# Will this change to a Trainium2 kernel pass its check?

The kernel runs 3 model parts in a row (sana, mpt1b, qwenmoe) on the 8 cores of one Trainium2 chip. It is written with Tile and Bass and kept as a source tree under src/, which a build step joins into one file. The check builds it, runs it in the instruction-level simulator with the race detector on, and compares the outputs with a reference. The source before the change passes.

## The change

~~~diff
--- a/src/common/exchange.py
+++ b/src/common/exchange.py
@@ -1,18 +1,21 @@
 from collections import deque
 from src.common.base import GROUPS
 DEPTH = 6
+TO_RANK0 = 6
 class Exchange:
     def __init__(self, kn, stack, sets, shared):
         self.kept = kn.kept
-        self.cc = stack.enter_context(kn.tc.collective(replica_groups=GROUPS, sems=sets + DEPTH + 1, shared_outs=shared))
-        self.free, self.ring = list(self.cc.sems[DEPTH + 1 :]), deque(self.cc.sems[:DEPTH])
+        self.cc = stack.enter_context(kn.tc.collective(replica_groups=GROUPS, sems=DEPTH + 1 + TO_RANK0 + sets, shared_outs=shared))
+        self.ring = deque(self.cc.sems[:DEPTH])
         self.direct = self.cc.sems[DEPTH]
+        self.to_rank0, self.landing = list(self.cc.sems[DEPTH + 1 :][:TO_RANK0]), deque(self.cc.sems[DEPTH + 1 + TO_RANK0 :])
         self.sets, self.leaving, self.on_direct = {}, deque(), None
         self.sent = kn.nc.gpsimd.remote_dma_broadcast_local_sem_inc
     def open(self, key):
         self.settle(DEPTH - 1)
-        one = self.sets[key] = {"landed": self.free.pop(0), "left": self.ring[0], "due": 0, "sources": []}
+        one = self.sets[key] = {"landed": self.landing[0], "left": self.ring[0], "due": 0, "sources": []}
         self.ring.rotate(-1)
+        self.landing.rotate(-1)
         self.leaving.append(one)
         return one
     def send(self, key, dst, src, pattern, sizes=None, spread="repeat"):
--- a/src/common/rank0.py
+++ b/src/common/rank0.py
@@ -8,7 +8,7 @@
 def send(kn, parts, buffers):
     ex = kn.ex
     ex.settle_direct()
-    landed = ex.free.pop(0)
+    landed = ex.to_rank0.pop(0)
     for arm in kn.tc.SwitchCoreId([mybir.EngineType.Pool], n=ARMS):
         rank = arm.logical % CORES
         peer, mask = get_cc_xor_peer_info(arm.logical, rank), engines(arm.logical - rank)
--- a/src/common/rows.py
+++ b/src/common/rows.py
@@ -14,14 +14,15 @@
             for a, b, cols in ((0, n, slice(0, n)),) if v.shape[0] == n else split.own(rank, n):
                 self.kn.nc.gpsimd.dma_start(out=self.raw[:, at + a : at + b], in_=v[cols].unsqueeze(0))
             at += n
-    def spread(self):
-        kn, at = self.kn, 0
+    def spread(self, which):
+        kn, ends = self.kn, [0]
         for dst, _ in self.wanted:
-            n = dst.shape[1]
-            ps = kn.psum("aux", [P, n], F32)
-            kn.nc.tensor.matmul(ps[:], lhsT=kn.const.ones[0:1, :].to_broadcast([1, P]), rhs=self.raw[:, at : at + n], start=True, stop=True)
+            ends.append(ends[-1] + dst.shape[1])
+        for i in which:
+            dst, (a, b) = self.wanted[i][0], ends[i : i + 2]
+            ps = kn.psum("aux", [P, b - a], F32)
+            kn.nc.tensor.matmul(ps[:], lhsT=kn.const.ones[0:1, :].to_broadcast([1, P]), rhs=self.raw[:, a:b], start=True, stop=True)
             kn.evac.copy(dst, ps[:], "act")
-            at += n
 class Padded:
     def __init__(self, kn, name, columns, count):
         self.tiles, self.turn = [kn.tile(f"{name}{i}", [P, ROW], BF16) for i in range(count)], 0
--- a/src/main.py
+++ b/src/main.py
@@ -7,7 +7,7 @@
 from src.common.pipeline import Pipeline
 from src.common.stream import Stream
 AXES = ("core_a", "core_b", "hbm")
-SETS = 45
+SETS = 20
 def input_shard_spec():
     cols, rows = (None, AXES), (AXES, None)
     spec = {f"{layer}_w_{w}": cols for layer in ("mpt1b", "qwenmoe") for w in "qkv"}
--- a/src/mpt1b/qkv.py
+++ b/src/mpt1b/qkv.py
@@ -25,13 +25,11 @@
         late_mean.without_mean(kn, t[:], accs[i][:], mean, kn["qkv_g"][:, i, :])
         kn.evac.scale(out, t[:], by, "act")
     return qk
-def sums(kn):
-    out, done = kn.keep("qkv_g", [P, 3, COLS], F32), []
-    for i, n in enumerate("qkv"):
-        done.append(late_mean.sums(kn, kn["m_g_a_col"], [P] * KT, [kn[f"mpt1b_{n}"][k] for k in range(KT)]))
-        if i:
-            late_mean.spread(kn, out[:, i - 1, :], done[i - 1], 0, "act")
-    late_mean.spread(kn, out[:, 2, :], done[2], 0, "act")
+def sums(kn, n):
+    return late_mean.sums(kn, kn["m_g_a_col"], [P] * KT, [kn[f"mpt1b_{n}"][k] for k in range(KT)])
+def spread_sums(kn, n, columns):
+    out = kn.kept.get("qkv_g") or kn.keep("qkv_g", [P, 3, COLS], F32)
+    late_mean.spread(kn, out[:, "qkv".index(n), :], columns, 0, "act")
 def turn_qk(kn, s, qk):
     ps = transpose.blocks(kn, qk, 4)
     qt = kn.keep("m_qt", [P, HEADS, P], BF16, slot=s)
--- a/src/qwenmoe/keys.py
+++ b/src/qwenmoe/keys.py
@@ -11,7 +11,8 @@
     keys = kn.ins["qwenmoe_k_past"][:, :, :, :].rearrange("b h (q j) e -> (b h q) j e", j=QUARTER)
     return piece(raw, (raw[:], keys[:, i * STEP : (i + 1) * STEP, :]))
 def turn(kn, i, engine=None):
-    raw, ps, engine = kn["k_raw", i], kn.psum("tp", [P, STEP, P], BF16), engine or ("act", "dve")[i % 2]
+    engine = engine or ("act", "dve")[i % 2]
+    raw, ps = kn["k_raw", i], kn.psum("tp" if engine == "act" else "aux", [P, STEP, P], BF16)
     for j in range(STEP):
         kn.nc.tensor.transpose(out=ps[:, j, :], in_=raw[:, j, :], identity=kn.const.ident[:])
     copy = kn.evac.copy(kn["key_t"][:, :, i * STEP : (i + 1) * STEP], ps[:].rearrange("e j p -> e p j"), engine)
--- a/src/qwenmoe/norm.py
+++ b/src/qwenmoe/norm.py
@@ -3,11 +3,12 @@
 from src.common.columns import send
 from src.qwenmoe.config import COLS, EPS, SEQS, TOKENS
 ROWS = 32
-def send_normal(kn):
-    y = kn["y1", 0]
+def normal(kn):
+    y, h = kn["y1", 0], kn.tile("q_rows", [P, COLS], BF16)
     norm.send_stats(kn, ("q_x", 0), y[:], TOKENS)
-    h = kn.tile("q_rows", [P, COLS], BF16)
     kn.nc.vector.tensor_tensor(out=h[0:ROWS, :], in0=y[0:ROWS, :], in1=kn["gains"][0:ROWS, 2, :], op=ALU.mult)
+    return h
+def send_normal(kn, h):
     ps = transpose.blocks(kn, h[0:ROWS, :], 2, rows=ROWS, ways=2)
     out = kn.tile("q_cols", [P, 2, SEQS], BF16)
     kn.evac.copy(out[:], ps[:, :, TOKENS], "dve")
--- a/src/qwenmoe/oproj.py
+++ b/src/qwenmoe/oproj.py
@@ -17,9 +17,11 @@
     return kn["g0"][:, 0, 0:16, :].rearrange("p k t -> p (k t)")
 def finish(kn):
     got, x, y = received(kn), rows(kn), scratch.view(kn, "rows")
-    for c in range(0, D, CHUNK):
-        acc, at = kn.psum("acc", [SEQS, CHUNK], F32), slice(c, c + CHUNK)
-        accumulate(kn, [kn.const.odd16[0:32], kn.const.sum16[:]], [(acc[:], [x[:, at], got[:, at]])])
-        kn.evac.copy(y[:, at], acc[:], ("dve", "act")[c // CHUNK % 2])
+    chunks = [(slice(c, c + CHUNK), kn.psum("acc", [SEQS, CHUNK], F32)) for c in range(0, D, CHUNK)]
+    for at, acc in chunks:
+        accumulate(kn, [kn.const.odd16[0:32]], [(acc[:], [x[:, at]])], last=False)
+    for i, (at, acc) in enumerate(chunks):
+        accumulate(kn, [kn.const.sum16[:]], [(acc[:], [got[:, at]])], first=False)
+        kn.evac.copy(y[:, at], acc[:], ("dve", "act")[i % 2])
     kn.nc.sync.dma_start(out=kn.outs[2][:, :], in_=y)
 
--- a/src/schedule.py
+++ b/src/schedule.py
@@ -44,32 +44,27 @@
     load(loads.output(kn))
     load(loads.up(kn))
     load(loads.down(kn))
-    rows.spread()
-    oproj.residual(kn)
     kn.stream.small(up.vector_loads(kn) + norms.gain_loads(kn) + attend.slope_loads(kn))
     for prepare in (state.prepare, down.prepare, keys.prepare, attend.prepare, kn.const.attention):
         prepare(kn)
     qkv.keys_values(kn, (2, 3), later)
-def sana(kn):
+    return rows
+def sana(kn, rows):
     mixes = {}
     qkv.prepare_rows(kn)
     qs = {0: qkv.queries(kn, 0)}
     state.collect(kn)
     kn.const.sequences(kn)
-    def mix_of(s):
-        mixes[s] = mix.mix(kn, s, qkv.turn_queries(kn, qs[s]))
-    def send_mix(s):
-        mix.send_mix(kn, s, mix.turn_mix(kn, mixes[s]))
-    qs[1] = qkv.queries(kn, 1)
-    mix_of(0)
-    qs[2] = qkv.queries(kn, 2)
-    send_mix(0)
-    mix_of(1)
-    mix_of(2)
-    send_mix(1)
-    qs[3] = qkv.queries(kn, 3)
-    send_mix(2)
-    mix_of(3)
+    rows.spread(range(0, 2))
+    oproj.residual(kn)
+    for s in range(1, 4):
+        qs[s] = qkv.queries(kn, s)
+        if s > 1:
+            mix.send_mix(kn, s - 2, mix.turn_mix(kn, mixes[s - 2]))
+        rows.spread(range(s + 1, s + 2))
+        mixes[s - 1] = mix.mix(kn, s - 1, qkv.turn_queries(kn, qs[s - 1]))
+    mix.send_mix(kn, 2, mix.turn_mix(kn, mixes[2]))
+    mixes[3] = mix.mix(kn, 3, qkv.turn_queries(kn, qs[3]))
     weights = mpt_loads.qkv(kn, step=8)
     kn.stream.load(weights[:3])
     kn.stream.hold("q", 3)
@@ -91,15 +86,19 @@
         if s:
             up.send_hidden(kn, s - 1, h)
         h = hidden
+    columns = {"q": mpt_qkv.sums(kn, "q")}
     up.send_hidden(kn, 2, h)
+    columns["k"] = mpt_qkv.sums(kn, "k")
     for s in range(3):
         down.down(kn, s)
         if s:
             norms.send_first(kn, s - 1, h)
         h = norms.first(kn, s)
         down.send_stats(kn, s)
+    columns["v"] = mpt_qkv.sums(kn, "v")
     norms.send_first(kn, 2, h)
-    mpt_qkv.sums(kn)
+    for n, c in columns.items():
+        mpt_qkv.spread_sums(kn, n, c)
     return last
 def mpt1b(kn, last):
     mpt_qkv.prepare(kn)
@@ -148,7 +147,6 @@
     kn.stream.load(q_loads.qkv(kn), limit=2048)
     mpt_mlp.turn_hidden(kn, 0, hs[0])
     mpt_mlp.down(kn, 0)
-    down.down(kn, 3)
     mpt_mlp.turn_hidden(kn, 1, hs[1])
     kn.ex.settle(1)
     for i in range(3):
@@ -157,13 +155,15 @@
     kn.stream.load(q_loads.values(kn))
     mpt_mlp.down(kn, 1)
     out.reduce(kn, 0)
-    q_norm.send_normal(kn)
+    h = q_norm.normal(kn)
+    q_qkv.prepare(kn)
+    down.down(kn, 3)
+    q_norm.send_normal(kn, h)
 def last(kn):
     hidden = mpt_mlp.up(kn, 2)
     for i in range(3, 6):
         keys.turn(kn, i)
     kn.stream.load((keys.load(kn, i) for i in range(6, 8)), limit=2048)
-    q_qkv.prepare(kn)
     products = q_qkv.project(kn)
     kn.stream.load(q_loads.output(kn), limit=4096)
     q_qkv.scale(kn, *products)
@@ -172,10 +172,10 @@
     q_qkv.rotate(kn)
     mpt_mlp.turn_hidden(kn, 2, hidden)
     q_attend.columns(kn)
+    out.reduce(kn, 1)
+    scores = q_attend.rows(kn)
     down.send_rows(kn, (3,))
     out.send_rows(kn, (0,))
-    out.reduce(kn, 1)
-    scores = q_attend.rows(kn)
     q_attend.softmax(kn, scores)
     out.send_rows(kn, (1,))
     mpt_mlp.down(kn, 2)
@@ -191,8 +191,7 @@
     q_oproj.finish(kn)
 def run(kn):
     with kn.tc.manual_schedule():
-        head(kn)
-        mpt1b(kn, sana(kn))
+        mpt1b(kn, sana(kn, head(kn)))
         last(kn)
         kn.ex.settle_direct()
         kn.ex.settle()
~~~

## Review

The diff replaces the one-use list ex.free by a rotating deque ex.landing and cuts SETS from 45 to 20, so landed semaphores are now reused. This look asks, from the hunk in src/common/exchange.py, who increments and waits on the landed semaphores, and with what counts.

~~~text
$ cat -n src/common/exchange.py | sed -n '1,80p'
1	from collections import deque
2	from src.common.base import GROUPS
3	DEPTH = 6
4	class Exchange:
5	    def __init__(self, kn, stack, sets, shared):
6	        self.kept = kn.kept
7	        self.cc = stack.enter_context(kn.tc.collective(replica_groups=GROUPS, sems=sets + DEPTH + 1, shared_outs=shared))
8	        self.free, self.ring = list(self.cc.sems[DEPTH + 1 :]), deque(self.cc.sems[:DEPTH])
9	        self.direct = self.cc.sems[DEPTH]
10	        self.sets, self.leaving, self.on_direct = {}, deque(), None
11	        self.sent = kn.nc.gpsimd.remote_dma_broadcast_local_sem_inc
12	    def open(self, key):
13	        self.settle(DEPTH - 1)
14	        one = self.sets[key] = {"landed": self.free.pop(0), "left": self.ring[0], "due": 0, "sources": []}
15	        self.ring.rotate(-1)
16	        self.leaving.append(one)
17	        return one
18	    def send(self, key, dst, src, pattern, sizes=None, spread="repeat"):
19	        one = self.sets.get(key) or self.open(key)
20	        one["due"] += self.cc.remote_dma_broadcast_einops(
21	            dst, src, remote_sem=one["landed"], local_sem=one["left"], sizes=sizes, **{spread: pattern}
22	        )
23	        one["sources"].append(src)
24	    def arrived(self, key, buffers):
25	        mark = self.cc.wait_inc(self.sets[key]["landed"], self.sets[key]["due"], acquire=buffers)
26	        self.kept["event", "arrived", *key] = mark
27	    def settle_direct(self):
28	        if self.on_direct:
29	            n, sources = self.on_direct
30	            self.cc.wait_inc(self.direct, n, acquire_for_writing=sources, block_collective=True)
31	            self.on_direct = None
32	    def settle(self, leave=0):
33	        while len(self.leaving) > leave:
34	            one = self.leaving.popleft()
35	            n = self.sent * len(one["sources"])
36	            self.cc.wait_inc(one["left"], n, acquire_for_writing=one["sources"], block_collective=True)
~~~

Lines 12 to 26 show that open takes a landed semaphore and send adds to due; nothing there checks that the previous key on a semaphore was awaited. From the src/schedule.py hunks, this look asks what stands around the moved rows.spread.

~~~text
$ cat -n src/schedule.py | sed -n '24,103p'
24	    kn.const = Constants(kn)
25	    ln1.prepare(kn)
26	    rows = OwnRows(kn, [oproj.bias_row(kn), up.gain_row(kn), *norms.gain_rows(kn)])
27	    kn.keep("keep_last", [P, 1], F32)
28	    for rank in arms.ranks(kn, mybir.EngineType.Pool):
29	        mix.prepare(kn, rank)
30	        rows.load(rank)
31	    ln1.moments(kn, 0)
32	    ln1.on_act(kn, 1, 0)
33	    vectors.turn(kn, "ln1_vec", kn["vec_rows"])
34	    xs = [ln1.normal(kn, 0)]
35	    ln1.on_act(kn, 1, 1)
36	    xs.append(ln1.normal(kn, 1))
37	    ln1.bias_rows(kn)
38	    qkv.prepare(kn)
39	    later = []
40	    def more(s):
41	        ln1.moments(kn, s)
42	        later.append(ln1.normal(kn, s))
43	    qkv.keys_values(kn, (0, 1), xs, True, [lambda: more(2), lambda: more(3)])
44	    load(loads.output(kn))
45	    load(loads.up(kn))
46	    load(loads.down(kn))
47	    rows.spread()
48	    oproj.residual(kn)
49	    kn.stream.small(up.vector_loads(kn) + norms.gain_loads(kn) + attend.slope_loads(kn))
50	    for prepare in (state.prepare, down.prepare, keys.prepare, attend.prepare, kn.const.attention):
51	        prepare(kn)
52	    qkv.keys_values(kn, (2, 3), later)
53	def sana(kn):
54	    mixes = {}
55	    qkv.prepare_rows(kn)
56	    qs = {0: qkv.queries(kn, 0)}
57	    state.collect(kn)
58	    kn.const.sequences(kn)
59	    def mix_of(s):
60	        mixes[s] = mix.mix(kn, s, qkv.turn_queries(kn, qs[s]))
61	    def send_mix(s):
62	        mix.send_mix(kn, s, mix.turn_mix(kn, mixes[s]))
63	    qs[1] = qkv.queries(kn, 1)
64	    mix_of(0)
65	    qs[2] = qkv.queries(kn, 2)
66	    send_mix(0)
67	    mix_of(1)
68	    mix_of(2)
69	    send_mix(1)
70	    qs[3] = qkv.queries(kn, 3)
71	    send_mix(2)
72	    mix_of(3)
73	    weights = mpt_loads.qkv(kn, step=8)
74	    kn.stream.load(weights[:3])
75	    kn.stream.hold("q", 3)
76	    kn.stream.load(weights[3:])
77	    h = None
78	    for s in range(3):
79	        oproj.project_out(kn, s)
80	        if s:
81	            up.send_normal(kn, s - 1, h)
82	        else:
83	            last = mix.turn_mix(kn, mixes[3], "mix3")
84	        h = up.scaled(kn, s)
85	        oproj.send_stats(kn, s)
86	    columns = up.sums(kn)
87	    up.send_normal(kn, 2, h)
88	    up.spread_sums(kn, columns)
89	    for s in range(3):
90	        hidden = up.up(kn, s)
91	        if s:
92	            up.send_hidden(kn, s - 1, h)
93	        h = hidden
94	    up.send_hidden(kn, 2, h)
95	    for s in range(3):
96	        down.down(kn, s)
97	        if s:
98	            norms.send_first(kn, s - 1, h)
99	        h = norms.first(kn, s)
100	        down.send_stats(kn, s)
101	    norms.send_first(kn, 2, h)
102	    mpt_qkv.sums(kn)
103	    return last
~~~

The exchange file did not show the order of the keys. This look, from the later hunks of src/schedule.py, asks where the sends of the MPT and Qwen phases stand and what surrounds the moved down.down(kn, 3), q_norm.normal and q_qkv.prepare.

~~~text
$ cat -n src/schedule.py | sed -n '104,183p'
104	def mpt1b(kn, last):
105	    mpt_qkv.prepare(kn)
106	    mpt_oproj.prepare(kn)
107	    accs, ps = {0: mpt_qkv.begin(kn, 0)}, {}
108	    kn.stream.hold("arrived", "h1", 2)
109	    kn.stream.load(mpt_loads.output(kn) + mpt_loads.up(kn), limit=4096)
110	    qk = {0: mpt_qkv.finish(kn, 0, accs[0])}
111	    attend.slope_rows(kn)
112	    accs[1] = mpt_qkv.begin(kn, 1)
113	    def attend_to(s):
114	        mpt_qkv.turn_qk(kn, s, qk[s])
115	        ps[s] = [attend.scores(kn, s, h) for h in range(2)]
116	    attend_to(0)
117	    qk[1] = mpt_qkv.finish(kn, 1, accs[1])
118	    accs[2] = mpt_qkv.begin(kn, 2)
119	    attend.send_mix(kn, 0, ps[0])
120	    mix.send_mix(kn, 3, last)
121	    attend_to(1)
122	    qk[2] = mpt_qkv.finish(kn, 2, accs[2])
123	    attend.send_mix(kn, 1, ps[1])
124	    attend_to(2)
125	    mpt_oproj.project(kn, 0)
126	    attend.send_mix(kn, 2, ps[2])
127	    norms.send_second(kn, 0)
128	    oproj.project_out(kn, 3)
129	    mpt_oproj.project(kn, 1)
130	    columns = mpt_mlp.sums(kn, 0)
131	    norms.send_second(kn, 1)
132	    mpt_mlp.spread_sums(kn, 0, columns)
133	    columns = mpt_mlp.sums(kn, 1)
134	    up.send_normal(kn, 3, up.scaled(kn, 3))
135	    oproj.send_stats(kn, 3)
136	    mpt_mlp.spread_sums(kn, 1, columns)
137	    hs = {0: mpt_mlp.up(kn, 0)}
138	    mpt_oproj.project(kn, 2)
139	    hidden = up.up(kn, 3)
140	    norms.send_second(kn, 2)
141	    hs[1] = mpt_mlp.up(kn, 1)
142	    up.send_hidden(kn, 3, hidden)
143	    down.send_rows(kn, range(3))
144	    kn.stream.hold("m_up", 0)
145	    kn.stream.load(sum(mpt_loads.down(kn), []), limit=4096)
146	    kn.stream.load((keys.load(kn, i) for i in range(3)), limit=2048)
147	    kn.stream.load(q_loads.small(kn))
148	    kn.stream.load(q_loads.qkv(kn), limit=2048)
149	    mpt_mlp.turn_hidden(kn, 0, hs[0])
150	    mpt_mlp.down(kn, 0)
151	    down.down(kn, 3)
152	    mpt_mlp.turn_hidden(kn, 1, hs[1])
153	    kn.ex.settle(1)
154	    for i in range(3):
155	        keys.turn(kn, i)
156	    kn.stream.load((keys.load(kn, i) for i in range(3, 6)), limit=2048)
157	    kn.stream.load(q_loads.values(kn))
158	    mpt_mlp.down(kn, 1)
159	    out.reduce(kn, 0)
160	    q_norm.send_normal(kn)
161	def last(kn):
162	    hidden = mpt_mlp.up(kn, 2)
163	    for i in range(3, 6):
164	        keys.turn(kn, i)
165	    kn.stream.load((keys.load(kn, i) for i in range(6, 8)), limit=2048)
166	    q_qkv.prepare(kn)
167	    products = q_qkv.project(kn)
168	    kn.stream.load(q_loads.output(kn), limit=4096)
169	    q_qkv.scale(kn, *products)
170	    for i in range(6, keys.CHUNKS):
171	        keys.turn(kn, i, "act")
172	    q_qkv.rotate(kn)
173	    mpt_mlp.turn_hidden(kn, 2, hidden)
174	    q_attend.columns(kn)
175	    down.send_rows(kn, (3,))
176	    out.send_rows(kn, (0,))
177	    out.reduce(kn, 1)
178	    scores = q_attend.rows(kn)
179	    q_attend.softmax(kn, scores)
180	    out.send_rows(kn, (1,))
181	    mpt_mlp.down(kn, 2)
182	    q_attend.values(kn)
183	    q_oproj.project(kn)
~~~

The schedule shows that down.down(kn, 3) leaves line 151 for a place after out.reduce(kn, 0), that rows.spread leaves line 47, and that two row sends move past q_attend.rows. These lines did not list the keys, so this grep asks which keys are sent and awaited, and which code takes the to-rank-0 semaphores.

~~~text
$ grep -rnE 'ex\.|arrived\(|\bsend\(|send_stats\(|rank0|\barrive|sets\[|\.free\b|wanted|SETS' src
src/mpt1b/mlp.py:36:        kn.ex.settle(2)
src/mpt1b/mlp.py:44:    kn.ex.send(("part", s), got, part[:].rearrange("p (r c) -> p r c", c=COLS), "R p S c -> S p R c", spread="rearrange")
src/mpt1b/mlp.py:45:    kn.ex.arrived(("part", s), [got])
src/mpt1b/attend.py:40:    send(kn, ("m_mix", s), kn["g0"][:, s], mix)
src/mpt1b/out.py:1:from src.common import rank0
src/mpt1b/out.py:23:    rank0.send(kn, parts, done)
src/mpt1b/norms.py:19:    send(kn, (to, s), kn["g1"][:, s], turn(kn, h, "m_cols", 2, "act", ways=2), spread=16)
src/mpt1b/oproj.py:14:    norm.send_stats(kn, ("m_x2", s), x2)
src/main.py:10:SETS = 45
src/main.py:29:        kn.ex = Exchange(kn, stack, SETS, [kn[t][:] for t in ("g0", "g1", "stats", "q_ht")] + [kn[t][:, :] for t in ("y0", "y1_rows")])
src/qwenmoe/norm.py:8:    norm.send_stats(kn, ("q_x", 0), y[:], TOKENS)
src/qwenmoe/norm.py:14:    send(kn, ("q_h", 0), kn["q_ht"], out, spread=16)
src/qwenmoe/oproj.py:1:from src.common import rank0
src/qwenmoe/oproj.py:15:    rank0.send(kn, [(lambda r: got[SEQS * r : SEQS * (r + 1), :], part)], [got])
src/sana/down.py:1:from src.common import norm, rank0
src/sana/down.py:12:def send_stats(kn, s):
src/sana/down.py:13:    norm.send_stats(kn, ("x3", s), kn["x3"][:, s, 0:256])
src/sana/down.py:21:    rank0.send(kn, parts, done)
src/sana/mix.py:24:    send(kn, ("mix", s), kn["g0"][:, s], cols, spread=16)
src/sana/up.py:33:    send(kn, ("h2", s), kn["g1"][:, s], turn(kn, h, "cols", 3, "act", ways=2), tail=TAIL, spread=16)
src/sana/up.py:42:    send(kn, ("hid", s), kn["g0"][:, s], turn(kn, h[:, 0:COLS], "cols", 4, "dve", ways=4), spread=HID_P // 8)
src/sana/oproj.py:20:def send_stats(kn, s):
src/sana/oproj.py:21:    norm.send_stats(kn, ("x2", s), kn["res", s][:])
src/schedule.py:85:        oproj.send_stats(kn, s)
src/schedule.py:100:        down.send_stats(kn, s)
src/schedule.py:108:    kn.stream.hold("arrived", "h1", 2)
src/schedule.py:135:    oproj.send_stats(kn, 3)
src/schedule.py:153:    kn.ex.settle(1)
src/schedule.py:197:        kn.ex.settle_direct()
src/schedule.py:198:        kn.ex.settle()
src/common/norm.py:2:def send_stats(kn, key, x, rows=slice(0, P)):
src/common/norm.py:7:    kn.ex.send(key, dst, st[rows, :], "R p c -> S p R c")
src/common/norm.py:8:    kn.ex.arrived(key, [dst])
src/common/rank0.py:8:def send(kn, parts, buffers):
src/common/rank0.py:10:    ex.settle_direct()
src/common/rank0.py:11:    landed = ex.free.pop(0)
src/common/rank0.py:16:            ex.cc.remote_dma(
src/common/rank0.py:17:                dst(rank), src, remote_sem=landed, local_sem=ex.direct,
src/common/rank0.py:22:            ex.cc.wait_inc(landed, CORES * sent, acquire=buffers)
src/common/rank0.py:23:    ex.on_direct = sent, [src for _, src in parts]
(56 lines in all)
~~~

The schedule named the moved calls but gave no placement of their tiles. This grep asks, from the tile names in the hunks (qkv_g, q_rows, raw, y1), where the memory plans place them and which tiles stand beside or over them.

~~~text
$ grep -rnE 'qkv_g|q_rows|own_rows|"raw|"y1"|y1|"gains"|k_raw|key_t|"aux"|class .*Plan|def plan|plan import' src
src/mpt1b/plan.py:7:    "m_x2": ("c", 0, 1), "y1": ("b", 9728, 3), "m_rows": ("kt", 4096, 2), "m_cols": ("kt", 0, 7),
src/mpt1b/plan.py:10:    "qkv_g": ("a", 1024, 1), "m_free": ("a", 4096, 2), "gains": ("d", 1152, 1),
src/mpt1b/attend.py:20:    sc = kn.psum("aux", [P, n], F32)
src/mpt1b/qkv.py:25:        late_mean.without_mean(kn, t[:], accs[i][:], mean, kn["qkv_g"][:, i, :])
src/mpt1b/qkv.py:29:    out, done = kn.keep("qkv_g", [P, 3, COLS], F32), []
src/mpt1b/out.py:7:    acc, got = kn.psum("aux", [P, COLS], F32), received(kn, s)
src/mpt1b/out.py:10:    y = kn.keep("y1", [P, COLS], BF16, slot=s)
src/mpt1b/out.py:17:        y, to = kn["y1", s], kn["y1_rows"][s * P : (s + 1) * P, :]
src/mpt1b/out.py:26:    kn.nc.sync.dma_start(out=kn.outs[1][at, :], in_=kn["y1_rows"][at, :], cond=kn.pid < 1)
src/mpt1b/norms.py:6:    g = kn.keep("gains", [P, 3, COLS], BF16)
src/mpt1b/norms.py:16:    late_mean.scaled(kn, h[:], x, shift(kn, key, s), kn["gains"][:, gain, :])
src/main.py:27:        for name, out in (("y0", outs[0]), ("y1_rows", outs[1])):
src/main.py:29:        kn.ex = Exchange(kn, stack, SETS, [kn[t][:] for t in ("g0", "g1", "stats", "q_ht")] + [kn[t][:, :] for t in ("y0", "y1_rows")])
src/qwenmoe/norm.py:7:    y = kn["y1", 0]
src/qwenmoe/norm.py:9:    h = kn.tile("q_rows", [P, COLS], BF16)
src/qwenmoe/norm.py:10:    kn.nc.vector.tensor_tensor(out=h[0:ROWS, :], in0=y[0:ROWS, :], in1=kn["gains"][0:ROWS, 2, :], op=ALU.mult)
src/qwenmoe/plan.py:4:    "key_t": ("kt", 0, 1), "k_raw": ("a", 2048, 3), "values": ("r2", 16384, 1), "q_ht": ("st", 2112, 1),
src/qwenmoe/plan.py:5:    "q_rows": ("c", 6720, 1), "q_cols": ("c", 7744, 1), "swap": ("d", 0, 1), "q_vec": ("d", 256, 1), "q_vec_rows": ("d", 288, 1), "q_p": ("con", 1984, 1), "sum_tmp": ("con", 768, 1),
src/qwenmoe/attend.py:15:    pe, sc = kn.nc.tensor, kn.psum("aux", [PAIRS, PAST + 1], F32)
src/qwenmoe/attend.py:34:    ps, new = kn.psum("tp", [P, 2, PAIRS], BF16), kn.psum("aux", [P, PAIRS], F32)
src/qwenmoe/qkv.py:23:    r, two, by = norm.scale(kn), scratch.view(kn, "scale2"), kn.psum("aux", [P, SEQS], F32)
src/qwenmoe/qkv.py:38:    dve, vec, two, ps = kn.nc.vector, kn["q_vec"], scratch.view(kn, "split"), kn.psum("aux", [P, 2 * HEADS * SEQS], F32)
src/qwenmoe/keys.py:8:    kn.keep("key_t", [P, P, QUARTER], BF16)
src/qwenmoe/keys.py:10:    raw = kn.keep("k_raw", [P, STEP, E], BF16, slot=i)
src/qwenmoe/keys.py:14:    raw, ps, engine = kn["k_raw", i], kn.psum("tp", [P, STEP, P], BF16), engine or ("act", "dve")[i % 2]
src/qwenmoe/keys.py:17:    copy = kn.evac.copy(kn["key_t"][:, :, i * STEP : (i + 1) * STEP], ps[:].rearrange("e j p -> e p j"), engine)
src/qwenmoe/keys.py:23:    return kn["key_t"][:, 4 * pair : 4 * pair + 4, :].rearrange("e q j -> e (q j)")
src/sana/mix.py:6:    ps = kn.psum("aux", [P, HW + 16], F32)
src/sana/state.py:8:    ps = kn.psum("aux", [P, 3, 132], F32)
src/sana/plan.py:10:    "mix3": ("a", 0, 1), "own_rows": ("a", 4096, 1), "keep_last": ("b", 8672, 1), "sana_g_m": ("d", 0, 1), "gb_m_col": ("con", 3712, 1),
src/common/rows.py:9:        self.raw = kn.tile("own_rows", [1, sum(dst.shape[1] for dst, _ in wanted)], BF16)
src/common/rows.py:21:            ps = kn.psum("aux", [P, n], F32)
src/common/late_mean.py:11:    ps, out = kn.psum("aux", shape, F32), kn.tile("sum_cols", [P, 2, *shape[1:]], BF16)
src/common/late_mean.py:25:    ps = kn.psum("aux", list(out.shape), F32)
src/memory.py:1:from src.mpt1b.plan import PLACES as MPT1B
src/memory.py:2:from src.qwenmoe.plan import PLACES as QWENMOE
src/memory.py:3:from src.sana.plan import PLACES as SANA
src/memory.py:28:BANKS = {"acc": (0, 4), "tp": (4, 2), "aux": (6, 2)}
~~~

The greps showed 31 or more keys sent against 20 landing semaphores, own_rows at a 4096, qkv_g at a 1024, q_rows at c 6720 and swap, q_vec at d. Hazards opened: reuse of landed counts; own_rows overwritten before its later spreads; q_rows or q_vec over tiles of down.down(kn, 3); PSUM ring orders. This look, from own_rows in src/sana/plan.py, asks who shares region a, b, c and d.

~~~text
$ cat -n src/sana/plan.py | sed -n '1,30p'
1	W = 280 * 18 * 2
2	QKV = 288 * 18 * 2
3	PLACES = {
4	    "sana_wk": ("r1", 0, 1), "sana_wv": ("r1", QKV, 1), "sana_wq": ("r1", 2 * QKV, 1),
5	    "sana_wo": ("r2", 0, 1), "sana_wup": ("r2", W, 1), "sana_wdown": ("r2", 2 * W, 1),
6	    "sana_k": ("b", 0, 1), "sana_v": ("b", 2304, 1), "cols": ("kt", 8832, 7),
7	    "sana_qt": ("b", 5120, 2), "state": ("b", 6656, 1), "key_sum": ("b", 7424, 1), "den": ("b", 7456, 2), "scaled": ("kt", 7680, 1),
8	    "xn": ("r3", 0, 4), "res": ("c", 0, 1), "x3": ("c", 4480, 1),
9	    "rows0": ("c", 6720, 1), "rows1": ("c", 7488, 1), "rows2": ("c", 8256, 1), "rows3": ("c", 9024, 1), "rows4": ("c", 9792, 1),
10	    "mix3": ("a", 0, 1), "own_rows": ("a", 4096, 1), "keep_last": ("b", 8672, 1), "sana_g_m": ("d", 0, 1), "gb_m_col": ("con", 3712, 1),
11	    "ln1_mv": ("kt", 16000, 1), "ln1_sum": ("con", 1568, 3), "ln1_square": ("kt", 8832, 1), "sana_mv": ("kt", 16032, 4), "up_g": ("kt", 5120, 1), "up_b": ("kt", 6240, 1), "b_o": ("kt", 2240, 1),
12	}
~~~

This look, from the imports at src/memory.py:1-3 and BANKS at line 28, asks which tiles take which bytes.

~~~text
$ cat -n src/memory.py | sed -n '1,80p'
1	from src.mpt1b.plan import PLACES as MPT1B
2	from src.qwenmoe.plan import PLACES as QWENMOE
3	from src.sana.plan import PLACES as SANA
4	REGIONS = {
5	    "g0": 20480,
6	    "g1": 20480,
7	    "x": 17920,
8	    "kt": 16384,
9	    "st": 2624,
10	    "r1": 32768,
11	    "r2": 32768,
12	    "r3": 24576,
13	    "r4": 8192,
14	    "con": 3904,
15	    "a": 8192,
16	    "b": 11264,
17	    "c": 10560,
18	    "d": 2688,
19	}
20	COMMON = {
21	    "g0": ("g0", 0, 1), "g1": ("g1", 0, 1), "x": ("x", 0, 1), "stats": ("st", 0, 1),
22	    "ident": ("con", 0, 1), "block": ("con", 256, 1), "causal": ("con", 512, 1),
23	    "vec_rows": ("con", 768, 1), "ln1_vec": ("con", 1024, 1), "ln_stats": ("con", 1184, 2),
24	    "sum16": ("con", 1440, 1), "odd16": ("con", 1472, 1), "ones": ("con", 1504, 1), "half": ("con", 1536, 1),
25	    "sum_cols": ("con", 1664, 3), "stat_out": ("d", 896, 8), "mean_var": ("con", 1760, 4), "rstd": ("con", 1888, 2),
26	}
27	PLACES = COMMON | SANA | MPT1B | QWENMOE
28	BANKS = {"acc": (0, 4), "tp": (4, 2), "aux": (6, 2)}
~~~

This look, from q_rows and q_vec in src/qwenmoe/plan.py:4-5, asks for the places of the Qwen tiles which q_norm.normal and q_qkv.prepare now write ahead of down.down(kn, 3).

~~~text
$ cat -n src/qwenmoe/plan.py | sed -n '1,20p'
1	ROWS = 16 * 256 * 2
2	PLACES = {
3	    "qwenmoe_q": ("r3", 0, 1), "qwenmoe_k": ("r3", ROWS, 1), "qwenmoe_v": ("r3", 2 * ROWS, 1), "q_wo": ("r1", 0, 1),
4	    "key_t": ("kt", 0, 1), "k_raw": ("a", 2048, 3), "values": ("r2", 16384, 1), "q_ht": ("st", 2112, 1),
5	    "q_rows": ("c", 6720, 1), "q_cols": ("c", 7744, 1), "swap": ("d", 0, 1), "q_vec": ("d", 256, 1), "q_vec_rows": ("d", 288, 1), "q_p": ("con", 1984, 1), "sum_tmp": ("con", 768, 1),
6	}
~~~

The Qwen plan puts q_rows at c 6720, which is also where the Sana plan puts rows0, with rows1 at c 7488 around q_cols at c 7744. The moved q_norm.normal now writes q_rows before down.down(kn, 3). This look, from that moved call, asks which tiles down.down reads and writes.

~~~text
$ cat -n src/sana/down.py | sed -n '1,30p'
1	from src.common import norm, rank0
2	from src.common.base import ALU, BF16, P
3	from src.sana.config import COLS, HID_KT, HID_P, SLOTS
4	from src.sana.project import project
5	def prepare(kn):
6	    kn.keep("x3", [P, 4, COLS], BF16)
7	    kn.nc.gpsimd.memset(kn["g0"][96:P, :, HID_KT - 1, :], 1.0)
8	def down(kn, s):
9	    acc = project(kn, "down", kn["g0"], kn["sana_wdown"], s, [HID_P] * (HID_KT - 1) + [HID_P + 1])
10	    x3 = kn["x3"][:, s, :]
11	    kn.nc.vector.tensor_tensor(out=x3, in0=kn["res", s][:], in1=acc[:], op=ALU.add)
12	def send_stats(kn, s):
13	    norm.send_stats(kn, ("x3", s), kn["x3"][:, s, 0:256])
14	def send_rows(kn, slots):
15	    parts, done = [], []
16	    for s in slots:
17	        rows, x3 = kn["y0"][SLOTS[s] : SLOTS[s] + P, :], kn["x3"][:, s, :]
18	        parts.append((lambda r, rows=rows: rows[:, 256 * r : 256 * r + 256], x3[:, 0:256]))
19	        parts.append((lambda r, rows=rows: rows[:, 2048 + 24 * r : 2072 + 24 * r], x3[:, 256:COLS]))
20	        done.append(rows)
21	    rank0.send(kn, parts, done)
22	def store(kn, s):
23	    at = slice(SLOTS[s], SLOTS[s] + P)
24	    kn.nc.sync.dma_start(out=kn.outs[0][at, :], in_=kn["y0"][at, :], cond=kn.pid < 1)
~~~

The hunks did not show who owns rows0 to rows4 or what q_qkv.prepare writes. This grep asks for the code lines that make or read the row tiles, and for the tiles which q_qkv.prepare and the small loads make.

~~~text
$ grep -rnE 'rows[0-9{]|OwnRows|def (gain|bias)_row|def gain_rows|\"swap\"|\"q_vec|sana_g_m|\"b_o\"|\"up_g\"|\.row\(|m_free|mix3|def prepare|"x3"|raw\[' src
src/mpt1b/plan.py:10:    "qkv_g": ("a", 1024, 1), "m_free": ("a", 4096, 2), "gains": ("d", 1152, 1),
src/mpt1b/attend.py:10:def prepare(kn):
src/mpt1b/qkv.py:6:def prepare(kn):
src/mpt1b/qkv.py:19:    mean, r = norms.moments(kn, "x3", s)
src/mpt1b/qkv.py:24:        t = kn.tile("m_free", [P, COLS], F32)
src/mpt1b/norms.py:5:def gain_rows(kn):
src/mpt1b/norms.py:13:    return (kn["sana_mv", ("x2", s)] if key == "x3" else kn["late_mv", ("x3", s)])[:, 0:1]
src/mpt1b/norms.py:21:    return scaled(kn, "x3", s, kn["x3"][:, s, 0:COLS], 0)
src/mpt1b/oproj.py:5:def prepare(kn):
src/mpt1b/oproj.py:13:    kn.nc.vector.tensor_tensor(out=x2, in0=kn["x3"][:, s, 0:COLS], in1=acc[:], op=ALU.add)
src/qwenmoe/plan.py:5:    "q_rows": ("c", 6720, 1), "q_cols": ("c", 7744, 1), "swap": ("d", 0, 1), "q_vec": ("d", 256, 1), "q_vec_rows": ("d", 288, 1), "q_p": ("con", 1984, 1), "sum_tmp": ("con", 768, 1),
src/qwenmoe/loads.py:17:    raw, half = kn.keep("q_vec_rows", [8, P], BF16), E // 2
src/qwenmoe/loads.py:18:    out = [(raw[2 * i : 2 * i + 2, :], kn.ins[f"qwenmoe_b_{n}"][:].rearrange("(h e) -> h e", e=E)) for i, n in enumerate("qkv")]
src/qwenmoe/loads.py:20:        out += [(raw[row : row + 1, at : at + half], kn.ins[f"qwenmoe_{n}"][:, :]) for at in (0, half)]
src/qwenmoe/qkv.py:6:def prepare(kn):
src/qwenmoe/qkv.py:7:    swap, half, ident = kn.keep("swap", [P, P], BF16), E // 2, kn.const.ident
src/qwenmoe/qkv.py:10:    vectors.turn(kn, "q_vec", kn["q_vec_rows"])
src/qwenmoe/qkv.py:11:    sin = kn["q_vec"][0:half, SIN : SIN + 1]
src/qwenmoe/qkv.py:33:    dve.tensor_tensor(out=out, in0=out, in1=kn["q_vec"][:, 0 : 3 * HEADS].unsqueeze(2).to_broadcast(shape), op=ALU.add)
src/qwenmoe/qkv.py:38:    dve, vec, two, ps = kn.nc.vector, kn["q_vec"], scratch.view(kn, "split"), kn.psum("aux", [P, 2 * HEADS * SEQS], F32)
src/qwenmoe/qkv.py:40:        kn.nc.tensor.matmul(ps[:], lhsT=kn["swap"][:], rhs=two[:, i, :], start=i == 0, stop=i == 1)
src/qwenmoe/keys.py:7:def prepare(kn):
src/qwenmoe/keys.py:12:    return piece(raw, (raw[:], keys[:, i * STEP : (i + 1) * STEP, :]))
src/qwenmoe/keys.py:16:        kn.nc.tensor.transpose(out=ps[:, j, :], in_=raw[:, j, :], identity=kn.const.ident[:])
src/sana/down.py:5:def prepare(kn):
src/sana/down.py:6:    kn.keep("x3", [P, 4, COLS], BF16)
src/sana/down.py:10:    x3 = kn["x3"][:, s, :]
src/sana/down.py:13:    norm.send_stats(kn, ("x3", s), kn["x3"][:, s, 0:256])
src/sana/down.py:17:        rows, x3 = kn["y0"][SLOTS[s] : SLOTS[s] + P, :], kn["x3"][:, s, :]
src/sana/mix.py:25:def prepare(kn, rank):
src/sana/state.py:3:def prepare(kn):
src/sana/plan.py:8:    "xn": ("r3", 0, 4), "res": ("c", 0, 1), "x3": ("c", 4480, 1),
src/sana/plan.py:9:    "rows0": ("c", 6720, 1), "rows1": ("c", 7488, 1), "rows2": ("c", 8256, 1), "rows3": ("c", 9024, 1), "rows4": ("c", 9792, 1),
src/sana/plan.py:10:    "mix3": ("a", 0, 1), "own_rows": ("a", 4096, 1), "keep_last": ("b", 8672, 1), "sana_g_m": ("d", 0, 1), "gb_m_col": ("con", 3712, 1),
src/sana/plan.py:11:    "ln1_mv": ("kt", 16000, 1), "ln1_sum": ("con", 1568, 3), "ln1_square": ("kt", 8832, 1), "sana_mv": ("kt", 16032, 4), "up_g": ("kt", 5120, 1), "up_b": ("kt", 6240, 1), "b_o": ("kt", 2240, 1),
src/sana/up.py:7:def gain_row(kn):
src/sana/up.py:8:    g = kn.keep("sana_g_m", [P, COLS], BF16)
src/sana/up.py:9:    return g[:], kn.ins["sana_g_m"]
src/sana/up.py:30:    late_mean.scaled(kn, h[:, 0:COLS], kn["res", s][:], shift(kn, s), kn["sana_g_m"][:])
src/sana/up.py:37:    late_mean.without_mean(kn, t[:], acc[:], mean, kn["up_g"][:])
(56 lines in all)
~~~

src/sana/down.py:8-11 shows that down.down reads sana_wdown, g0 and res and writes x3; q_rows at c 6720 is none of these names. sana_wdown lies in r2 at 2W = 20160 and values in r2 at 16384, while line 157 now queues q_loads.values ahead of down.down(kn, 3). This look asks how long values is and what its load is split into.

~~~text
$ cat -n src/qwenmoe/loads.py | sed -n '1,40p'
1	from src.common.base import BF16, P
2	from src.common.split import k_major
3	from src.common.stream import Weights
4	from src.mpt1b import loads as mpt_loads
5	from src.qwenmoe.config import D, E, HEADS, PAIRS
6	def qkv(kn):
7	    return mpt_loads.qkv(kn, "qwenmoe", 4)
8	def output(kn):
9	    src = k_major(kn.ins["qwenmoe_w_o"][:, :])
10	    return Weights(kn, "q_wo", (0, 1, 2), D).pieces(lambda a, b, t: [(t[:], src[:, a:b, :])])
11	def values(kn, step=4):
12	    t = kn.keep("values", [P, PAIRS, 2, E], BF16)
13	    view = t[:].rearrange("p (b h) j e -> p b h j e", h=HEADS)
14	    src = kn.ins["qwenmoe_v_past"][:, :, :, :].rearrange("b h (p j) e -> p b h j e", j=2)
15	    return [(t, [(view[:, b : b + step], src[:, b : b + step]) for b in range(0, PAIRS // HEADS, step)])]
16	def small(kn):
17	    raw, half = kn.keep("q_vec_rows", [8, P], BF16), E // 2
18	    out = [(raw[2 * i : 2 * i + 2, :], kn.ins[f"qwenmoe_b_{n}"][:].rearrange("(h e) -> h e", e=E)) for i, n in enumerate("qkv")]
19	    for row, n in ((6, "cos"), (7, "sin")):
20	        out += [(raw[row : row + 1, at : at + half], kn.ins[f"qwenmoe_{n}"][:, :]) for at in (0, half)]
21	    return [(raw, out)]
~~~

Line 12 gives values the shape [P, PAIRS, 2, E] in BF16 from r2 16384, kept at the moment line 157 builds the load. This grep asks, from kn.keep there, how keep claims bytes, what a later kn[name] returns, and what PAIRS and E are, which decides the overlap with sana_wdown.

~~~text
$ grep -rnE 'def (keep|tile|psum|__getitem__|place|claim)|kept\b|PLACES\[|release|live|alloc|overlap|tile_from|^(PAIRS|HEADS|E|SEQS)\b|PAIRS.*=.*SEQS|manual_schedule|pool\(|\.tile\(name|at_offset' src
src/mpt1b/config.py:3:HEADS, E = 2, 128
src/mpt1b/mlp.py:23:            kn.kept["event", "m_up", s] = last
src/mpt1b/qkv.py:11:    kn.kept["event", "m_begin", s] = multiply(kn, s, accs, range(KT // 2))
src/mpt1b/qkv.py:18:    kn.kept["event", "m_qkv", s] = multiply(kn, s, accs, range(KT // 2, KT))
src/mpt1b/oproj.py:7:        kn.kept["m_x2", s] = kn.arena.tile("m_x2", [P, COLS], F32, part=s, at=4 * 280 * s)
src/mpt1b/oproj.py:11:    kn.kept["event", "m_o", s] = accumulate(kn, [kn["g0"][:, s, k, :] for k in range(KT)], [(acc[:], [w[k] for k in range(KT)])])
src/main.py:17:def tile_stack_sana_mpt1b_qwenmoe_kernel(tc, ins, outs):
src/main.py:24:            kn.kept["x", s] = kn.arena.tile("x", [P, 2240], BF16, part=s, at=4480 * s)
src/main.py:28:            kn.kept[name] = kn.nc.dram_tensor(name, list(out.shape), BF16)
src/qwenmoe/config.py:3:SEQS = 16
src/qwenmoe/config.py:4:HEADS, E = 2, 128
src/qwenmoe/config.py:7:PAIRS = SEQS * HEADS
src/qwenmoe/keys.py:18:    before = kn.kept.get(("key_copy", i - 1))
src/qwenmoe/keys.py:21:    kn.kept["key_copy", i] = copy, engine
src/sana/config.py:5:HEADS, E = 9, 32
src/sana/project.py:6:    kn.kept["event", name, s] = accumulate(kn, [buf[0:n, s, k, :] for k, n in enumerate(rows)], [(acc[:], [w[k][0:n] for k, n in enumerate(rows)])])
src/sana/qkv.py:11:    kn.kept["rows"] = Padded(kn, "rows", COLS, 5)
src/sana/qkv.py:45:    kn.kept["event", "q", s] = accumulate(kn, operands(kn, s, ks), [(pq[:], weights(kn, "q", ks))])
src/sana/oproj.py:11:        kn.kept["res", s] = kn.arena.tile("res", [P, COLS], F32, part=s, at=4 * COLS * s)
src/schedule.py:193:    with kn.tc.manual_schedule():
src/common/arena.py:10:        self.sbuf = stack.enter_context(tc.sbuf_pool(name="arena", bufs=1))
src/common/arena.py:11:        self.bank = stack.enter_context(tc.tile_pool(name="banks", bufs=1, space=bass.MemoryType.PSUM))
src/common/arena.py:12:    def tile(self, name, shape, dtype, part=None, at=0):
src/common/arena.py:19:    def psum(self, tag, shape, dtype):
src/common/stream.py:11:        self.ring = [kn.tc.alloc_semaphore(f"stream{i}") for i in range(RING)]
src/common/stream.py:36:            self.tiles.append(kn.arena.tile(name, [P, b - a, columns], BF16, part=i, at=a * columns * 2))
src/common/stream.py:37:        kn.kept[name] = self
src/common/stream.py:38:    def __getitem__(self, k):
src/common/consts.py:8:            t = kn.tile(name, shape, BF16)
src/common/consts.py:30:            t = kn.tile(name, shape, BF16)
src/common/columns.py:21:    out = kn.tile(name, list(ps.shape), BF16)
src/common/exchange.py:6:        self.kept = kn.kept
src/common/exchange.py:26:        self.kept["event", "arrived", *key] = mark
src/common/pipeline.py:5:        self.full, self.act, self.dve = (kn.tc.alloc_semaphore(f"pipeline_{n}") for n in ("full", "act", "dve"))
src/common/kernel.py:8:        self.kept = {}
src/common/kernel.py:11:    def keep(self, name, shape, dtype, slot=None):
src/common/kernel.py:12:        t = self.kept[name if slot is None else (name, slot)] = self.tile(name, shape, dtype)
src/common/kernel.py:16:    def __getitem__(self, name):
src/common/kernel.py:17:        return self.kept[name]
src/build.py:181:    def place(name):
~~~

The grep gave SEQS = 16, HEADS, E = 2, 128 and PAIRS = SEQS * HEADS, so values takes 32 * 2 * 128 * 2 = 16384 bytes, r2 16384 to 32768, over sana_wdown from 20160. It showed arena.tile and sbuf_pool, but not how a displaced tile is released. The run is to answer: does the late reader of sana_wdown give a deadlock or a bad read?

## Verdict

1. The change moves down.down(kn, 3) from src/schedule.py:151 to after out.reduce(kn, 0), past kn.stream.load(q_loads.values(kn)) at line 157.
2. src/sana/down.py:9 reads sana_wdown. src/sana/plan.py:1-5 places it in r2 from 2 * 280 * 18 * 2 = 20160. src/qwenmoe/loads.py:12 keeps values as [P, PAIRS, 2, E] in BF16: 32 * 2 * 128 * 2 = 16384 bytes from r2 16384, up to 32768. The two share bytes from 20160 on.
3. Before, the last read of sana_wdown stood ahead of the keep of values. Now values claims the bytes first in program order and the reader stands behind it under manual_schedule (src/schedule.py:193). The slot of values likely waits for the release of sana_wdown, which waits for a matmul that is not reached: a cycle. A bad read is the alternative if the arena frees without regard to later readers; its code was not read.
4. Landed semaphores: open now rotates through 20 and src/common/exchange.py:24-26 passes the key's own due to wait_inc. Whether a peer can increment one before the earlier wait is open.
5. q_rows at c 6720 begins where x3 ends (4480 + 4 * 280 * 2), so that is closed against x3. The placement against rows0 to rows4 is not traced.
6. own_rows at a 4096 and mix3 at a 0 in the later spreads, the number of wanted rows, and the PSUM rings of keys.turn and oproj.finish stay open. Step 3 weighs most.

Forecast: deadlock.

## The check

~~~text
tile_stack_sana_mpt1b_qwenmoe.py: 52 modules, 1510 lines
E   concourse.bass_interp.DeadlockException: Deadlock detected!
E   Tile values_5268 (needed by I-7036, InstRemoteWaitInc from src/common/stream.py:20) is waiting for a slot of tag 'values' (without tag= or offset=, a tile's tag is its name) of pool 'arena' (bufs=1); live tiles on the bytes of that tag's free slots: sana_wdown_0_1441.
E   If tiles on the same bytes must be live at the same time, give one of them other bytes, for example with offset= or a larger ring window.
Core 0 deadlocked waiting for tile slot values_5268 (space=SB, bytes=2097152, tag=Some("values_arena_95")) in I-7036
(cores stuck: [0]; every core's waits and its program are in check.log)
1 failed
~~~

## Finding the cause

The run answered the last question: the build deadlocks, with values waiting for bytes that sana_wdown part 0 holds, in an instruction of src/common/stream.py:20. This look, from that line of the message, asks how the stream issues and orders a load, which decides where the values load may stand.

~~~text
$ cat -n src/common/stream.py | sed -n '1,60p'
1	from src.common.base import BF16, P
2	from src.common.order import hold
3	RING = 12
4	LONG = 512
5	def cut(src, limit):
6	    run = 2 * src.shape[-1]
7	    return {"max_dma_last_dim": limit} if run > limit and run % limit == 0 else {}
8	class Stream:
9	    def __init__(self, kn):
10	        self.kn, self.tc, self.nc, self.turn = kn, kn.tc, kn.nc, 0
11	        self.ring = [kn.tc.alloc_semaphore(f"stream{i}") for i in range(RING)]
12	    def load(self, pieces, queue=None, limit=LONG, depth=RING):
13	        queue = queue or self.nc.sync
14	        pieces = list(pieces)
15	        for at in range(0, len(pieces), RING):
16	            group = pieces[at : at + RING]
17	            sems = [self.ring[(self.turn + i) % RING] for i in range(len(group))]
18	            self.turn += len(group)
19	            ends = [(sem, 16 * len(loads)) for sem, (_, loads) in zip(sems, group)]
20	            with self.tc.tile_critical(done={end: [tile] for end, (tile, _) in zip(ends, group)}):
21	                for i, (sem, (_, loads)) in enumerate(zip(sems, group)):
22	                    if i >= depth:
23	                        queue.wait_ge(*ends[i - depth])
24	                    for dst, src in loads:
25	                        queue.dma_start(out=dst, in_=src, **cut(src, limit)).then_inc(sem, 16)
26	    def small(self, pieces):
27	        for _, loads in pieces:
28	            for dst, src in loads:
29	                self.nc.gpsimd.dma_start(out=dst, in_=src)
30	    def hold(self, *event):
31	        hold(self.kn, self.nc.sync, self.kn[("event", *event)], "loads keep clear of the exchange")
32	class Weights:
33	    def __init__(self, kn, name, cuts, columns):
34	        self.cuts, self.tiles = list(zip(cuts, cuts[1:])), []
35	        for i, (a, b) in enumerate(self.cuts):
36	            self.tiles.append(kn.arena.tile(name, [P, b - a, columns], BF16, part=i, at=a * columns * 2))
37	        kn.kept[name] = self
38	    def __getitem__(self, k):
39	        return next(t[:, k - a, :] for (a, b), t in zip(self.cuts, self.tiles) if a <= k < b)
40	    def pieces(self, loads):
41	        return [(t, list(loads(a, b, t))) for (a, b), t in zip(self.cuts, self.tiles)]
42	def piece(tile, *loads):
43	    return tile, list(loads)
~~~

The check output named one waiting tile, values_5268. This grep asks, from the pointer to check.log in that output, whether another wait stands beside that of values_5268.

~~~text
$ grep -rnE 'values_5268|sana_wdown_0_1441|sana_wdown|eadlock' check.log
3:Core 0, ins I-7037, InstNoOp from src/common/stream.py:20 deadlocked waiting for instruction I-7036, InstRemoteWaitInc from src/common/stream.py:20 to start in instruction I-7037
4:Core 0, ins I-5270, BassTileCriticalSection from src/common/stream.py:20 deadlocked waiting for instruction I-7036, InstRemoteWaitInc from src/common/stream.py:20 to start in instruction I-5270
5:Core 0, ins I-5270, BassTileCriticalSection from src/common/stream.py:20 deadlocked waiting for instruction I-7037, InstNoOp from src/common/stream.py:20 to start in instruction I-5270
6:Core 0, ins I-5275, InstRemoteWaitInc from src/common/stream.py:20 deadlocked waiting for instruction I-7036, InstRemoteWaitInc from src/common/stream.py:20 to complete in instruction I-5275
7:Core 0, ins I-5275, InstRemoteWaitInc from src/common/stream.py:20 deadlocked waiting for instruction I-5270, BassTileCriticalSection from src/common/stream.py:20 to start in instruction I-5275
8:Core 0, ins I-7038, InstNoOp from src/common/stream.py:20 deadlocked waiting for instruction I-5270, BassTileCriticalSection from src/common/stream.py:20 to start in instruction I-7038
9:Core 0, ins I-7038, InstNoOp from src/common/stream.py:20 deadlocked waiting for instruction I-5275, InstRemoteWaitInc from src/common/stream.py:20 to start in instruction I-7038
10:Core 0, ins I-7039, InstRemoteWaitInc from src/common/stream.py:20 deadlocked waiting for instruction I-5275, InstRemoteWaitInc from src/common/stream.py:20 to complete in instruction I-7039
11:Core 0, ins I-7039, InstRemoteWaitInc from src/common/stream.py:20 deadlocked waiting for instruction I-7038, InstNoOp from src/common/stream.py:20 to start in instruction I-7039
12:Core 0, ins I-7055, InstNoOp from src/common/pipeline.py:8 deadlocked waiting for instruction I-7038, InstNoOp from src/common/stream.py:20 to start in instruction I-7055
13:Core 0, ins I-5282, BassTileCriticalSection from src/common/pipeline.py:8 deadlocked waiting for instruction I-7055, InstNoOp from src/common/pipeline.py:8 to start in instruction I-5282
14:Core 0, ins I-5323, InstRemoteWaitInc from src/common/pipeline.py:8 deadlocked waiting for instruction I-5282, BassTileCriticalSection from src/common/pipeline.py:8 to start in instruction I-5323
15:Core 0, ins I-5324, InstRemoteWaitInc from src/common/pipeline.py:8 deadlocked waiting for instruction I-5282, BassTileCriticalSection from src/common/pipeline.py:8 to start in instruction I-5324
16:Core 0, ins I-5324, InstRemoteWaitInc from src/common/pipeline.py:8 deadlocked waiting for instruction I-5323, InstRemoteWaitInc from src/common/pipeline.py:8 to start in instruction I-5324
17:Core 0, ins I-5325, InstRemoteWaitInc from src/common/pipeline.py:8 deadlocked waiting for instruction I-5324, InstRemoteWaitInc from src/common/pipeline.py:8 to start in instruction I-5325
[cut]
~~~

From the hunk of src/schedule.py that moved down.down(kn, 3), this look asks for the present lines around the values load, so that a place behind the last reader of sana_wdown can be chosen.

~~~text
$ cat -n src/schedule.py | sed -n '138,190p'
138	    hidden = up.up(kn, 3)
139	    norms.send_second(kn, 2)
140	    hs[1] = mpt_mlp.up(kn, 1)
141	    up.send_hidden(kn, 3, hidden)
142	    down.send_rows(kn, range(3))
143	    kn.stream.hold("m_up", 0)
144	    kn.stream.load(sum(mpt_loads.down(kn), []), limit=4096)
145	    kn.stream.load((keys.load(kn, i) for i in range(3)), limit=2048)
146	    kn.stream.load(q_loads.small(kn))
147	    kn.stream.load(q_loads.qkv(kn), limit=2048)
148	    mpt_mlp.turn_hidden(kn, 0, hs[0])
149	    mpt_mlp.down(kn, 0)
150	    mpt_mlp.turn_hidden(kn, 1, hs[1])
151	    kn.ex.settle(1)
152	    for i in range(3):
153	        keys.turn(kn, i)
154	    kn.stream.load((keys.load(kn, i) for i in range(3, 6)), limit=2048)
155	    kn.stream.load(q_loads.values(kn))
156	    mpt_mlp.down(kn, 1)
157	    out.reduce(kn, 0)
158	    h = q_norm.normal(kn)
159	    q_qkv.prepare(kn)
160	    down.down(kn, 3)
161	    q_norm.send_normal(kn, h)
162	def last(kn):
163	    hidden = mpt_mlp.up(kn, 2)
164	    for i in range(3, 6):
165	        keys.turn(kn, i)
166	    kn.stream.load((keys.load(kn, i) for i in range(6, 8)), limit=2048)
167	    products = q_qkv.project(kn)
168	    kn.stream.load(q_loads.output(kn), limit=4096)
169	    q_qkv.scale(kn, *products)
170	    for i in range(6, keys.CHUNKS):
171	        keys.turn(kn, i, "act")
172	    q_qkv.rotate(kn)
173	    mpt_mlp.turn_hidden(kn, 2, hidden)
174	    q_attend.columns(kn)
175	    out.reduce(kn, 1)
176	    scores = q_attend.rows(kn)
177	    down.send_rows(kn, (3,))
178	    out.send_rows(kn, (0,))
179	    q_attend.softmax(kn, scores)
180	    out.send_rows(kn, (1,))
181	    mpt_mlp.down(kn, 2)
182	    q_attend.values(kn)
183	    q_oproj.project(kn)
184	    for s in range(4):
185	        down.store(kn, s)
186	    for s in range(2):
187	        out.store(kn, s)
188	    out.reduce(kn, 2)
189	    out.send_rows(kn, (2,))
190	    out.store(kn, 2)
~~~

The printed lines of the log lead back to I-7036, and src/schedule.py:155 queues values before down.down(kn, 3) at line 160. down.down also reads g0, and the partial products of mpt_mlp.down(kn, 0) and mpt_mlp.down(kn, 1) are received before it now. This grep asks who uses g0, m_x2 and res.

~~~text
$ grep -rnE '"g0"|def received|"m_x2"|"res"|"part"|received\(' src
src/mpt1b/mlp.py:24:            mean, r = norms.moments(kn, "m_x2", s)
src/mpt1b/mlp.py:43:    got = received(kn, s)
src/mpt1b/mlp.py:44:    kn.ex.send(("part", s), got, part[:].rearrange("p (r c) -> p r c", c=COLS), "R p S c -> S p R c", spread="rearrange")
src/mpt1b/mlp.py:45:    kn.ex.arrived(("part", s), [got])
src/mpt1b/mlp.py:46:def received(kn, s):
src/mpt1b/mlp.py:47:    return kn["g0"][:, s, 0:16, :].rearrange("p (r c) t -> p r (c t)", c=2)
src/mpt1b/plan.py:7:    "m_x2": ("c", 0, 1), "y1": ("b", 9728, 3), "m_rows": ("kt", 4096, 2), "m_cols": ("kt", 0, 7),
src/mpt1b/attend.py:40:    send(kn, ("m_mix", s), kn["g0"][:, s], mix)
src/mpt1b/out.py:7:    acc, got = kn.psum("aux", [P, COLS], F32), received(kn, s)
src/mpt1b/out.py:11:    kn.nc.vector.tensor_tensor(out=y[:], in0=kn["m_x2", s][:], in1=acc[:], op=ALU.add)
src/mpt1b/norms.py:25:    send_scaled(kn, "m_h2", s, scaled(kn, "m_x2", s, kn["m_x2", s][:], 1))
src/mpt1b/oproj.py:7:        kn.kept["m_x2", s] = kn.arena.tile("m_x2", [P, COLS], F32, part=s, at=4 * 280 * s)
src/mpt1b/oproj.py:11:    kn.kept["event", "m_o", s] = accumulate(kn, [kn["g0"][:, s, k, :] for k in range(KT)], [(acc[:], [w[k] for k in range(KT)])])
src/mpt1b/oproj.py:12:    x2 = kn["m_x2", s][:]
src/mpt1b/oproj.py:14:    norm.send_stats(kn, ("m_x2", s), x2)
src/main.py:21:        kn.keep("g0", [P, 4, 20, P], BF16)
src/main.py:29:        kn.ex = Exchange(kn, stack, SETS, [kn[t][:] for t in ("g0", "g1", "stats", "q_ht")] + [kn[t][:, :] for t in ("y0", "y1_rows")])
src/qwenmoe/scratch.py:8:    "scale2": ("g1", 2080, (16, 2), BF16), "part": ("g0", 0, (16, 2048), BF16), "rows": ("g1", 0, (16, 2048), BF16),
src/qwenmoe/oproj.py:9:    part, w, mix = scratch.view(kn, "part"), kn["q_wo"], scratch.view(kn, "mix")
src/qwenmoe/oproj.py:14:    got = received(kn)
src/qwenmoe/oproj.py:16:def received(kn):
src/qwenmoe/oproj.py:17:    return kn["g0"][:, 0, 0:16, :].rearrange("p k t -> p (k t)")
src/qwenmoe/oproj.py:19:    got, x, y = received(kn), rows(kn), scratch.view(kn, "rows")
src/sana/down.py:7:    kn.nc.gpsimd.memset(kn["g0"][96:P, :, HID_KT - 1, :], 1.0)
src/sana/down.py:9:    acc = project(kn, "down", kn["g0"], kn["sana_wdown"], s, [HID_P] * (HID_KT - 1) + [HID_P + 1])
src/sana/down.py:11:    kn.nc.vector.tensor_tensor(out=x3, in0=kn["res", s][:], in1=acc[:], op=ALU.add)
src/sana/mix.py:24:    send(kn, ("mix", s), kn["g0"][:, s], cols, spread=16)
src/sana/plan.py:8:    "xn": ("r3", 0, 4), "res": ("c", 0, 1), "x3": ("c", 4480, 1),
src/sana/up.py:30:    late_mean.scaled(kn, h[:, 0:COLS], kn["res", s][:], shift(kn, s), kn["sana_g_m"][:])
src/sana/up.py:42:    send(kn, ("hid", s), kn["g0"][:, s], turn(kn, h[:, 0:COLS], "cols", 4, "dve", ways=4), spread=HID_P // 8)
src/sana/oproj.py:11:        kn.kept["res", s] = kn.arena.tile("res", [P, COLS], F32, part=s, at=4 * COLS * s)
src/sana/oproj.py:15:                kn.nc.gpsimd.tensor_tensor(out=kn["res", s][:, a:b], in0=kn["x", s][:, cols], in1=kn["b_o"][:, a:b], op=ALU.add)
src/sana/oproj.py:17:    acc = project(kn, "o", kn["g0"], kn["sana_wo"], s, [P] * KT)
src/sana/oproj.py:18:    x2 = kn["res", s][:]
src/sana/oproj.py:21:    norm.send_stats(kn, ("x2", s), kn["res", s][:])
src/memory.py:5:    "g0": 20480,
src/memory.py:21:    "g0": ("g0", 0, 1), "g1": ("g1", 0, 1), "x": ("x", 0, 1), "stats": ("st", 0, 1),
~~~

This look, from ("part", s) at src/mpt1b/mlp.py:44 in an earlier result, asks where the received partial products land relative to g0[:, 3], which down.down(kn, 3) reads.

~~~text
$ cat -n src/mpt1b/mlp.py | sed -n '1,60p'
1	from functools import partial
2	from src.common import late_mean, transpose
3	from src.common.base import ACTF, BF16, F32, P
4	from src.common.matmul import accumulate
5	from src.mpt1b import norms
6	from src.mpt1b.config import COLS, D, KT, UP
7	from src.mpt1b.loads import down_tile
8	HALF = 512
9	def sums(kn, i):
10	    at = slice(i * HALF, (i + 1) * HALF)
11	    return late_mean.sums(kn, kn["m_g_m_col"], [P] * KT, [kn["mpt_up"][k][:, at] for k in range(KT)])
12	def spread_sums(kn, i, columns):
13	    out = kn["m_up_g"] if i else kn.keep("m_up_g", [P, UP], BF16)
14	    late_mean.spread(kn, out[:, i * HALF : (i + 1) * HALF], columns, 0, "act", parts=1)
15	def up(kn, s):
16	    halves = [kn.psum("acc", [P, HALF], F32) for _ in range(UP // HALF)]
17	    w, h, g = kn["mpt_up"], kn.tile("m_hid", [P, UP], BF16), kn["m_up_g"]
18	    lhs = [kn["g1"][:, s, k, :] for k in range(KT)]
19	    for i, acc in enumerate(halves):
20	        at = slice(i * HALF, (i + 1) * HALF)
21	        last = accumulate(kn, lhs, [(acc[:], [w[k][:, at] for k in range(KT)])])
22	        if i == 0:
23	            kn.kept["event", "m_up", s] = last
24	            mean, r = norms.moments(kn, "m_x2", s)
25	        late_mean.without_mean(kn, acc[:], acc[:], mean, g[:, at])
26	        kn.nc.scalar.activation(out=h[:, at], in_=acc[:], func=ACTF.Gelu_apprx_tanh, scale=r)
27	    return h
28	def turn_hidden(kn, s, h):
29	    ps = transpose.blocks(kn, h, UP // P)
30	    ht = kn.keep("m_hid_t", [P, UP // P, P], BF16, slot=s)
31	    for i, e in enumerate(("dve", "act")):
32	        kn.evac.copy(ht[:, 4 * i : 4 * i + 4, :], ps[:, 4 * i : 4 * i + 4, :], e)
33	def down(kn, s):
34	    ht = kn["m_hid_t", s]
35	    if s == 2:
36	        kn.ex.settle(2)
37	    part, jobs, ks = kn.tile("m_part", [P, D], BF16), [], range(UP // P)
38	    for c in range(0, D, HALF):
39	        engine, at = ("dve", "act")[c // HALF % 2], slice(c, c + HALF)
40	        copy = partial(kn.evac.copy, part[:, at], engine=engine)
41	        jobs.append((kn.psum("acc", [P, HALF], F32), [ht[:, k, :] for k in ks], [down_tile(kn, k)[:, at] for k in ks], ((engine, lambda acc, copy=copy: copy(acc[:])),)))
42	    kn.pipeline.run(jobs, [ht, *kn["mpt_down0"].tiles, *kn["mpt_down1"].tiles], [part])
43	    got = received(kn, s)
44	    kn.ex.send(("part", s), got, part[:].rearrange("p (r c) -> p r c", c=COLS), "R p S c -> S p R c", spread="rearrange")
45	    kn.ex.arrived(("part", s), [got])
46	def received(kn, s):
47	    return kn["g0"][:, s, 0:16, :].rearrange("p (r c) t -> p r (c t)", c=2)
~~~

The mlp lines showed that parts 0 and 1 land in g0[:, 0] and g0[:, 1] (src/mpt1b/mlp.py:47), so they leave g0[:, 3] to down.down(kn, 3). The cycle named is thus that of the values load alone. The run is to answer whether the build gets past it with the load behind the last reader of sana_wdown.

The message names values_5268, wanted by the wait of the load's critical section (src/common/stream.py:20), and sana_wdown_0_1441, live on its bytes in r2. values starts at 16384 and is 16384 bytes long, sana_wdown starts at 20160. The change moved down.down(kn, 3), which reads sana_wdown (src/sana/down.py:9), from before the values load (src/schedule.py:155) to line 160. Under manual_schedule the load's wait needs the release of sana_wdown, which needs the matmuls of line 160. Those stand on the tensor engine behind mpt_mlp.down(kn, 1) at line 156, and check.log shows a pipeline section (I-5282, src/common/pipeline.py:8) waiting through I-7055 for I-7038 of src/common/stream.py:20 to start. In the source the matmuls of out.reduce stand between that call and line 160. With the load written ahead of line 160, the waits close a circle.

~~~diff
--- a/src/schedule.py
+++ b/src/schedule.py
@@ -152,12 +152,12 @@
     for i in range(3):
         keys.turn(kn, i)
     kn.stream.load((keys.load(kn, i) for i in range(3, 6)), limit=2048)
-    kn.stream.load(q_loads.values(kn))
     mpt_mlp.down(kn, 1)
     out.reduce(kn, 0)
     h = q_norm.normal(kn)
     q_qkv.prepare(kn)
     down.down(kn, 3)
+    kn.stream.load(q_loads.values(kn))
     q_norm.send_normal(kn, h)
 def last(kn):
     hidden = mpt_mlp.up(kn, 2)
~~~

The build likely gets past the wait for values, since sana_wdown has its last reader ahead of the load. The order of the loads on the sync queue is unchanged. The check likely passes; the risk left open is a semaphore race on the 20 rotating landing semaphores, or a second tile wait hidden so far.

~~~text
tile_stack_sana_mpt1b_qwenmoe.py: 52 modules, 1510 lines
Relative error of output 0 in the simulator: 2.700e-03
Relative error of output 1 in the simulator: 4.003e-03
Relative error of output 2 in the simulator: 4.813e-03
1 passed
~~~

The fix was run again with one part left out at a time (lines of the changed kernel):
- src/schedule.py:155: needed; without it: E   concourse.bass_interp.DeadlockException: Deadlock detected!
- src/schedule.py:161: needed; without it: E   KeyError: 'values'

## Why

The change moved down.down(kn, 3) in src/schedule.py behind the load of q_loads.values(kn). The tile values takes r2 from 16384 to 32768, and sana_wdown, which down.down reads, starts at r2 20160. The build stopped with values_5268 waiting for the bytes of the live tile sana_wdown_0_1441. The log also shows a section of src/common/pipeline.py:8 held, through I-7055, by I-7038 of src/common/stream.py:20; no run isolates that link. With the load moved directly behind down.down(kn, 3), the check passed; with the load at line 155 left in as well, the build deadlocked.

Read before the verdict: src/common/exchange.py:1-80, src/schedule.py:24-103, src/schedule.py:104-183, src/sana/plan.py:1-30, src/memory.py:1-80, src/qwenmoe/plan.py:1-20, src/sana/down.py:1-30, src/qwenmoe/loads.py:1-40.
